# Will this change to a Trainium2 kernel pass its check?

The kernel runs 3 model parts in a row (vitl, musicgen, llama1b) on the 8 cores of one Trainium2 chip. It is written with Tile and Bass and kept as a source tree under src/, which a build step joins into one file. The check builds it, runs it in the instruction-level simulator with the race detector on, and compares the outputs with a reference. The source before the change passes.

## The change

~~~diff
--- a/src/common/attend.py
+++ b/src/common/attend.py
@@ -50,6 +50,7 @@
     nc.tensor.wait_ge(s.act, n.act + 2)
     turn_top(0)
     keyed(1, 0)
+    nc.tensor.wait_ge(s.gp, n.gp)
     nc.tensor.wait_ge(s.dve, n.dve + 5)
     for b in range(NT):
         fold(0, b)
--- a/src/common/consts.py
+++ b/src/common/consts.py
@@ -8,17 +8,27 @@
     ("minus8", [8, 8, 128], BF), ("pick16", [128, 32], BF), ("odd", [128, 2, 32], BF), ("neghalf", [128, 1], FP), ("zeros", [128, 512], BF)])
 assert _END <= arena.STATE
 def diagonal(nc, t, pattern, value):
-    nc.gpsimd.affine_select(t, t, pattern, ALU.not_equal, value, base=0, channel_multiplier=1)
+    return nc.gpsimd.affine_select(t, t, pattern, ALU.not_equal, value, base=0, channel_multiplier=1)
 def build(k, n):
     nc, c, s = k.nc, k.sb, k.s
+    g, v = nc.gpsimd, nc.vector
+    g.memset(c["neghalf"][:], -0.5)
+    g.memset(c["ident"][:], 0.0).then_inc(s.gp, 1)
+    g.wait_ge(s.gp, n.gp + 1)
+    diagonal(nc, c["ident"][:], [[-1, 128]], 1.0).then_inc(s.gp, 1)
+    v.memset(c["zeros"][:], 0.0).then_inc(s.dve, 1)
+    v.memset(c["ones"][:], 1.0)
+    for name in ("q2", "picks", "pick16", "odd", "own"):
+        t = v.memset(c[name][:], 0.0)
+    t.then_inc(s.dve, 1)
+    return n._replace(gp=n.gp + 2, dve=n.dve + 2)
+def build_masks(k, n):
+    nc, c, s = k.nc, k.sb, k.s
     g = nc.gpsimd
-    g.memset(c["ident"][:], 0.0)
-    for name in ("half2", "minus3", "mask_qk", "mask_kq", "sel8", "minus8", "q2"):
+    for name in ("half2", "mask_qk", "mask_kq", "sel8", "minus8", "y0all"):
         g.memset(c[name][:], 0.0)
-    g.memset(c["y0all"][:], 0.0)
-    g.memset(c["neghalf"][:], -0.5).then_inc(s.gp, 1)
+    g.memset(c["minus3"][:], 0.0).then_inc(s.gp, 1)
     g.wait_ge(s.gp, n.gp + 1)
-    g.affine_select(c["ident"][:], c["ident"][:], [[-1, 128]], ALU.not_equal, 1.0, base=0, channel_multiplier=1).then_inc(s.gp, 1)
     diagonal(nc, c["minus3"][:], [[-1, 3], [0, 128]], -1.0)
     diagonal(nc, c["half2"][:], [[-1, 2], [0, 64]], 1.0)
     diagonal(nc, c["minus8"][:], [[-1, 8], [0, 128]], -1.0)
@@ -26,13 +36,7 @@
     for q, name in ((1, "mask_qk"), (-1, "mask_kq")):
         t = g.affine_select(c[name][:], c[name][:], [[-q, 128]], ALU.is_ge, NEG, base=0, channel_multiplier=q)
     t.then_inc(s.gp, 1)
-    v = nc.vector
-    v.memset(c["zeros"][:], 0.0).then_inc(s.dve, 1)
-    v.memset(c["ones"][:], 1.0)
-    for name in ("picks", "pick16", "odd", "own"):
-        t = v.memset(c[name][:], 0.0)
-    t.then_inc(s.dve, 1)
-    return n._replace(gp=n.gp + 3, dve=n.dve + 2)
+    return n._replace(gp=n.gp + 2)
 def build_picks(k, n):
     nc, c, s = k.nc, k.sb, k.s
     v = nc.vector
--- a/src/musicgen/project_cross.py
+++ b/src/musicgen/project_cross.py
@@ -1,10 +1,11 @@
-from src.common import norm_rows, rows
+from src.common import norm_rows, rows, warm
 from src.common.gather import send
 from src.common.sems import M_AG, M_AG2
 from src.musicgen import config as cfg
 def run(k, n):
     nc, s, sb = k.nc, k.s, k.sb
     rows.residual(k, ["hi", "lo"])
+    warm.idle(k, 4)
     nc.tensor.wait_ge(s.dve, n.dve)
     n = rows.project(k, n, "cmix", "m_wco", cfg.WCO, 4)
     src = k.ps[:, rows.BANK, :]
--- a/src/schedule.py
+++ b/src/schedule.py
@@ -26,19 +26,20 @@
         nc.tensor.wait_ge(s.dve, 1)
         warm.idle(k, 24)
         n = v_norm.run(k, n)
+        n = consts.build_masks(k, n)
         stream.vectors(k, nc.gpsimd, v_cfg.VEC_OWN, own_rows(k))
         nc.gpsimd.wait_ge(s.vec[v_cfg.VEC_OWN], 96)
         nc.gpsimd.wait_ge(s.pe, n.pe)
         exchange.tell(k, s.entered, release=[k.sb["x"][:], k.sb["xn"][:]])
         stream.issue(k, w[13:20], after=[(s.pe, n.pe)])
         n = v_attention.run(k, n)
-        stream.issue(k, w[20:23], after=[(s.sent[V_AT], 48)])
+        stream.issue(k, w[20:22], after=[(s.sent[V_AT], 48)])
         n = v_project.run(k, n)
         n = m_source.run(k, n)
-        stream.issue(k, w[23:26], after=[(s.sent[V_AG], 32)])
+        stream.issue(k, w[22:25], after=[(s.sent[V_AG], 32)])
         stream.vectors(k, nc.sync, m_cfg.VEC, m_plan.vectors(k))
         n = v_mlp.run(k, n)
-        stream.issue(k, w[26:27], after=[(s.sent[V_RS], 48)])
+        stream.issue(k, w[25:27], after=[(s.sent[V_RS], 48)])
         n = v_out.run(k, n)
         close(k, n)
     return n
@@ -63,7 +64,7 @@
         outputs.await_rows(k, s.rows[0], s.stored[0])
         stream.issue(k, w[40:45], after=[(s.sent[M_AG2], 32)])
         n = m_mlp.run(k, n)
-        stream.issue(k, w[45:46], after=[(s.sent[M_RS], 48)])
+        stream.issue(k, w[45:48], after=[(s.sent[M_RS], 48)])
         stream.vectors(k, nc.sync, l_cfg.VEC, l_plan.vectors(k))
         n = m_out.run(k, n)
         close(k, n)
@@ -77,7 +78,7 @@
         n = l_norm.gain(k, n)
         nc.gpsimd.wait_ge(s.lh, 16)
         outputs.send(k, "y1", "y1all", s.rows[1], ROWS1)
-        stream.issue(k, w[46:54], after=[(s.sent[ROWS1], outputs.SENT)])
+        stream.issue(k, w[48:54], after=[(s.sent[ROWS1], outputs.SENT)])
         outputs.await_rows(k, s.rows[1], s.stored[1])
         warm.idle(k, 9)
         n = l_gate_up.run(k, n)
--- a/src/vitl/norm_in.py
+++ b/src/vitl/norm_in.py
@@ -1,4 +1,4 @@
-from src.common.shapes import ACT, ALU, D, KT, NT
+from src.common.shapes import ACT, ALU, KT, NT
 from src.vitl import config as cfg
 LEAVE = (0, 1, 1, 0, 1, 1, 0, 1)
 BANKS = (4, 5, 6, 0, 1, 2, 3, 7)
@@ -9,34 +9,31 @@
     x, xn, st, mv, vcol = (sb[c] for c in ("x", "xn", "st_in", "mv_in", "vcol"))
     ident = sb["ident"]
     v, a, g = nc.vector, nc.scalar, nc.gpsimd
-    a.wait_ge(s.load[cfg.X + 2], 16)
-    a.activation(xn[:, 2, :], x[:, 2, :], ACT.Identity, scale=-1.0 / D, accum_out=mv[:, 2, 0:1]).then_inc(s.act, 1)
-    a.wait_ge(s.act, n.act + 1)
-    a.activation(xn[:, 2, :], x[:, 2, :], ACT.Square, bias=mv[:, 2, 0:1], accum_out=mv[:, 2, 1:2]).then_inc(s.act, 1)
-    g.wait_ge(s.act, n.act + 2)
-    g.tensor_scalar(mv[:, 2, 2:3], mv[:, 2, 1:2], 1.0 / D, cfg.EPS, ALU.mult, ALU.add).then_inc(s.gp, 1)
-    g.wait_ge(s.gp, n.gp + 1)
-    g.tensor_tensor(mv[:, 2, 3:4], mv[:, 2, 2:3], sb["neghalf"][:], ALU.pow).then_inc(s.gp, 1)
-    for i in range(2):
+    def norm(i):
+        v.wait_ge(s.gp, n.gp + 2 * i + 2)
+        v.tensor_scalar(xn[:, i, :], x[:, i, :], mv[:, i, 0:1], mv[:, i, 3:4], ALU.subtract, ALU.mult).then_inc(s.dve, 1)
+    for i in range(NT):
+        done = n.dve + (0, 2, 6)[i]
         v.wait_ge(s.load[cfg.X + i], 16)
         v.bn_stats(st[:, i, 0:6], x[:, i, 0:512])
         v.bn_stats(st[:, i, 6:12], x[:, i, 512:1024]).then_inc(s.dve, 1)
-        v.wait_ge(s.dve, n.dve + 2 * i + 1)
+        v.wait_ge(s.dve, done + 1)
         v.bn_aggr(mv[:, i, 0:2], st[:, i, :]).then_inc(s.dve, 1)
-        g.wait_ge(s.dve, n.dve + 2 * i + 2)
+        g.wait_ge(s.dve, done + 2)
         g.tensor_scalar(mv[:, i, 2:3], mv[:, i, 1:2], cfg.EPS, None, ALU.add).then_inc(s.gp, 1)
-        g.wait_ge(s.gp, n.gp + 2 * i + 3)
+        g.wait_ge(s.gp, n.gp + 2 * i + 1)
         g.tensor_tensor(mv[:, i, 3:4], mv[:, i, 2:3], sb["neghalf"][:], ALU.pow).then_inc(s.gp, 1)
-    v.wait_ge(s.pe, n.pe + 1)
-    v.tensor_copy(vcol[:, 0:23], k.ps[:, 7, 384:407]).then_inc(s.dve, 1)
-    for at, i, op in ((2, 2, ALU.add), (4, 0, ALU.subtract), (6, 1, ALU.subtract)):
-        v.wait_ge(s.gp, n.gp + at)
-        v.tensor_scalar(xn[:, i, :], x[:, i, :], mv[:, i, 0:1], mv[:, i, 3:4], op, ALU.mult).then_inc(s.dve, 1)
-    nc.tensor.wait_ge(s.gp, n.gp - 1)
+        if i == 1:
+            v.wait_ge(s.pe, n.pe + 1)
+            v.tensor_copy(vcol[:, 0:23], k.ps[:, 7, 384:407]).then_inc(s.dve, 1)
+            norm(0)
+    norm(1)
+    norm(2)
+    nc.tensor.wait_ge(s.gp, n.gp)
     nc.tensor.wait_ge(s.vec[cfg.VEC_IN], 16 * 6)
     nc.tensor.matmul(k.ps[:, 7, 384:407], lhsT=sb["vp"][:], rhs=ident[:23, :23], start=True, stop=True).then_inc(s.pe, 1)
-    for a_, i in enumerate((2, 0, 1)):
-        nc.tensor.wait_ge(s.dve, n.dve + 6 + a_)
+    for i in range(NT):
+        nc.tensor.wait_ge(s.dve, n.dve + (6, 9, 10)[i])
         for kk in range(KT):
             t = nc.tensor.matmul(k.ps[:, BANKS[kk], 128 * i : 128 * i + 128], lhsT=xn[:, i, 128 * kk : 128 * kk + 128], rhs=ident[:], start=True, stop=True)
         t.then_inc(s.pe, 1)
@@ -48,5 +45,5 @@
             a.activation(sb["hT"][:, kk, :], src, ACT.Identity, bias=bias, scale=gain).then_inc(s.act, 1)
         else:
             v.tensor_scalar(sb["hT"][:, kk, :], src, gain, bias, ALU.mult, ALU.add).then_inc(s.dve, 1)
-    return n._replace(pe=n.pe + 4, act=n.act + 5, dve=n.dve + 13, gp=n.gp + 6)
+    return n._replace(pe=n.pe + 4, act=n.act + 3, dve=n.dve + 15, gp=n.gp + 6)
 
~~~

## Review

Nothing has been printed so far beyond the change itself, which splits consts.build, moves mask building behind v_norm, rewrites norm_in and shifts stream.issue ranges. What does the schedule look like around these calls, and what order do the streams take?

~~~text
$ cat -n src/schedule.py | sed -n '1,80p'
1	from concourse import bass
2	from src.common import consts, exchange, outputs, reduce, stream, warm
3	from src.common.section import close, section
4	from src.common.sems import L_AG, L_FIN, L_RS, M_AG, M_AG2, M_AT, M_RS, MISC, ROWS0, ROWS1, V_AG, V_AT, V_RS
5	from src.common.shapes import HALF, J, NT
6	from src.llama1b import config as l_cfg, down as l_down, gate_up as l_gate_up, norm as l_norm, plan as l_plan
7	from src.musicgen import attention as m_attention, config as m_cfg, cross as m_cross, mlp as m_mlp, norm_in as m_norm
8	from src.musicgen import out as m_out, plan as m_plan, project as m_project, project_cross as m_project_cross, source as m_source
9	from src.vitl import attention as v_attention, config as v_cfg, mlp as v_mlp, norm_in as v_norm, out as v_out, plan as v_plan, project as v_project
10	EXP_LN = "natural_log_exp_and_others"
11	def own_rows(k):
12	    pid = k.nc.gpsimd.partition_id()
13	    x, own = k.io["vitl_x"], k.sb["own"]
14	    return [(own[64 * h + J * i : 64 * h + J * i + J, :], x[bass.ds(pid * J + 128 * i, J), HALF * h : HALF * h + HALF]) for i in range(NT) for h in range(2)]
15	def loads(k):
16	    return stream.check(v_plan.loads(k) + m_plan.loads_source(k) + m_plan.loads(k) + l_plan.loads(k))
17	def vitl(k, n, w):
18	    nc, s = k.nc, k.s
19	    with section(k, "vitl", s.done[0]):
20	        stream.vectors(k, nc.scalar, v_cfg.VEC_IN, v_plan.vectors_in(k))
21	        nc.scalar.preload_act_table_set(EXP_LN)
22	        stream.issue(k, w[0:8])
23	        n = consts.build(k, n)
24	        stream.issue(k, w[8:13])
25	        stream.vectors(k, nc.sync, v_cfg.VEC_MID, v_plan.vectors_mid(k))
26	        nc.tensor.wait_ge(s.dve, 1)
27	        warm.idle(k, 24)
28	        n = v_norm.run(k, n)
29	        stream.vectors(k, nc.gpsimd, v_cfg.VEC_OWN, own_rows(k))
30	        nc.gpsimd.wait_ge(s.vec[v_cfg.VEC_OWN], 96)
31	        nc.gpsimd.wait_ge(s.pe, n.pe)
32	        exchange.tell(k, s.entered, release=[k.sb["x"][:], k.sb["xn"][:]])
33	        stream.issue(k, w[13:20], after=[(s.pe, n.pe)])
34	        n = v_attention.run(k, n)
35	        stream.issue(k, w[20:23], after=[(s.sent[V_AT], 48)])
36	        n = v_project.run(k, n)
37	        n = m_source.run(k, n)
38	        stream.issue(k, w[23:26], after=[(s.sent[V_AG], 32)])
39	        stream.vectors(k, nc.sync, m_cfg.VEC, m_plan.vectors(k))
40	        n = v_mlp.run(k, n)
41	        stream.issue(k, w[26:27], after=[(s.sent[V_RS], 48)])
42	        n = v_out.run(k, n)
43	        close(k, n)
44	    return n
45	def musicgen(k, n, w):
46	    nc, s = k.nc, k.s
47	    with section(k, "musicgen", s.done[1], [(s.stored[0], "y0all")]):
48	        n = m_norm.run(k, n)
49	        reduce.emptied(k, v_cfg.REDUCE)
50	        nc.gpsimd.wait_ge(s.ag[3], 16)
51	        m_source.send(k)
52	        nc.gpsimd.memset(k.sb["y1all"][:], 0.0).then_inc(s.gp, 1)
53	        n = n._replace(gp=n.gp + 1)
54	        stream.issue(k, w[27:34], after=[(s.sent[M_AG], 32)])
55	        n = m_attention.run(k, n)
56	        stream.issue(k, w[34:40], after=[(s.sent[ROWS0], outputs.SENT)])
57	        nc.gpsimd.wait_ge(s.rs[0], 48)
58	        outputs.send(k, "y0", "y0all", s.rows[0], ROWS0)
59	        n = m_project.run(k, n)
60	        n = m_cross.queries(k, n)
61	        n = m_cross.run(k, n)
62	        n = m_project_cross.run(k, n)
63	        outputs.await_rows(k, s.rows[0], s.stored[0])
64	        stream.issue(k, w[40:45], after=[(s.sent[M_AG2], 32)])
65	        n = m_mlp.run(k, n)
66	        stream.issue(k, w[45:46], after=[(s.sent[M_RS], 48)])
67	        stream.vectors(k, nc.sync, l_cfg.VEC, l_plan.vectors(k))
68	        n = m_out.run(k, n)
69	        close(k, n)
70	    return n
71	def llama1b(k, n, w):
72	    nc, s = k.nc, k.s
73	    chunks = range(l_cfg.CHUNKS)
74	    with section(k, "llama1b", s.done[2], [(s.stored[1], "y1all")] + [(s.stored[2 + c], f"y2_{c}") for c in chunks]):
75	        n = l_norm.run(k, n)
76	        reduce.emptied(k, m_cfg.REDUCE)
77	        n = l_norm.gain(k, n)
78	        nc.gpsimd.wait_ge(s.lh, 16)
79	        outputs.send(k, "y1", "y1all", s.rows[1], ROWS1)
80	        stream.issue(k, w[46:54], after=[(s.sent[ROWS1], outputs.SENT)])
~~~

The schedule shows the order: issue w[0:8], consts.build, v_norm.run, then an own-rows load on gpsimd that writes the own tile, tell with x and xn released, and issues by range. What does the current consts.py place and initialise, on which engines and semaphores?

~~~text
$ cat -n src/common/consts.py | sed -n '1,70p'
1	from src.common import arena
2	from src.common.arena import BF, FP
3	from src.common.shapes import ALU, AX, J, NT
4	NEG = -(2.0 ** 100)
5	TABLE, _END = arena.stack(arena.CONSTS, [
6	    ("ident", [128, 128], BF), ("mask_qk", [128, 128], BF), ("mask_kq", [128, 128], BF), ("ones", [128, 64], BF),
7	    ("picks", [128, NT, 64], BF), ("half2", [2, 2, 64], BF), ("sel8", [8, 4, 2, 64], BF), ("minus3", [3, 3, 128], BF),
8	    ("minus8", [8, 8, 128], BF), ("pick16", [128, 32], BF), ("odd", [128, 2, 32], BF), ("neghalf", [128, 1], FP), ("zeros", [128, 512], BF)])
9	assert _END <= arena.STATE
10	def diagonal(nc, t, pattern, value):
11	    nc.gpsimd.affine_select(t, t, pattern, ALU.not_equal, value, base=0, channel_multiplier=1)
12	def build(k, n):
13	    nc, c, s = k.nc, k.sb, k.s
14	    g = nc.gpsimd
15	    g.memset(c["ident"][:], 0.0)
16	    for name in ("half2", "minus3", "mask_qk", "mask_kq", "sel8", "minus8", "q2"):
17	        g.memset(c[name][:], 0.0)
18	    g.memset(c["y0all"][:], 0.0)
19	    g.memset(c["neghalf"][:], -0.5).then_inc(s.gp, 1)
20	    g.wait_ge(s.gp, n.gp + 1)
21	    g.affine_select(c["ident"][:], c["ident"][:], [[-1, 128]], ALU.not_equal, 1.0, base=0, channel_multiplier=1).then_inc(s.gp, 1)
22	    diagonal(nc, c["minus3"][:], [[-1, 3], [0, 128]], -1.0)
23	    diagonal(nc, c["half2"][:], [[-1, 2], [0, 64]], 1.0)
24	    diagonal(nc, c["minus8"][:], [[-1, 8], [0, 128]], -1.0)
25	    diagonal(nc, c["sel8"][:], [[-1, 4], [-4, 2], [0, 64]], 1.0)
26	    for q, name in ((1, "mask_qk"), (-1, "mask_kq")):
27	        t = g.affine_select(c[name][:], c[name][:], [[-q, 128]], ALU.is_ge, NEG, base=0, channel_multiplier=q)
28	    t.then_inc(s.gp, 1)
29	    v = nc.vector
30	    v.memset(c["zeros"][:], 0.0).then_inc(s.dve, 1)
31	    v.memset(c["ones"][:], 1.0)
32	    for name in ("picks", "pick16", "odd", "own"):
33	        t = v.memset(c[name][:], 0.0)
34	    t.then_inc(s.dve, 1)
35	    return n._replace(gp=n.gp + 3, dve=n.dve + 2)
36	def build_picks(k, n):
37	    nc, c, s = k.nc, k.sb, k.s
38	    v = nc.vector
39	    with nc.allow_low_precision("sums of one 1 and zeros"):
40	        for i in range(NT):
41	            v.reduce_sum(c["picks"][:, i, J * i : J * i + J], c["ident"][:].rearrange("p (r j) -> p j r", j=J), axis=AX.X)
42	        v.reduce_sum(c["pick16"][:, :16].rearrange("p (i j) -> p i j", j=8), c["ident"][:].rearrange("p (i r j) -> p i j r", i=2, j=8), axis=AX.X)
43	    for h in range(2):
44	        src = c["ident"][:, 64 * h : 64 * h + 32].rearrange("p (i j o) -> p i j o", i=2, o=2)[:, :, :, 1]
45	        t = v.tensor_copy(c["odd"][:, h, :16].rearrange("p (i j) -> p i j", j=8), src)
46	    t.then_inc(s.dve, 1)
47	    return n._replace(dve=n.dve + 1)
~~~

The schedule change moves load 22 to the issue after V_AG and load 25 to the issue after V_RS. Where do the musicgen loads land?

~~~text
$ cat -n src/musicgen/plan.py | sed -n '1,80p'
1	from src.common import arena
2	from src.common.arena import BF, KB
3	from src.common.plan import LAYERS
4	from src.common.shapes import CORES, D, HALF, KT, NT, OWN
5	from src.common.stream import Load, parts, tiles
6	from src.musicgen import config as cfg
7	WEIGHTS = {
8	    "m_wck": ([128, cfg.MK, 128], BF, 24 * KB), "m_wcv": ([128, cfg.MK, 128], BF, 24 * KB + 1536),
9	    "m_wq": ([128, KT, 128], BF, 27 * KB), "m_wk": ([128, KT, 128], BF, 29 * KB), "m_wv": ([128, KT, 128], BF, 31 * KB),
10	    "m_wo": ([128, D], BF, 33 * KB), "m_wcq": ([128, KT, D], BF, 35 * KB), "m_wco": ([128, KT, D], BF, 51 * KB),
11	    "m_wup": ([128, KT, 512], BF, 67 * KB), "m_wdn": ([128, 4, D], BF, 75 * KB),
12	}
13	OTHERS, END = arena.stack(LAYERS, [
14	    ("mem", [128, 128 * cfg.MK], BF), ("memT", [128, cfg.MK, 128], BF), ("kvmine", [128, 2, 128], BF),
15	    ("kv", [128, CORES, 2, 128], BF), ("cq", [128, CORES, 2, 64], BF), ("cp", [128, CORES, 2, OWN], BF),
16	    ("ctop", [128, CORES], BF), ("ctopT", [CORES, 2, 64], BF), ("crec", [128, CORES, OWN], arena.FP),
17	    ("cmix", [128, CORES * OWN + 16], BF), ("y1all", [128, NT, D], BF)])
18	TABLE = WEIGHTS | OTHERS
19	def loads_source(k):
20	    sb, io = k.sb, k.io
21	    return [Load(cfg.WCK, sb["m_wck"][:], tiles(io["musicgen_w_ck"])), Load(cfg.WCV, sb["m_wcv"][:], tiles(io["musicgen_w_cv"])),
22	            Load(cfg.MEM, sb["mem"][:], io["musicgen_mem"])]
23	def loads(k):
24	    sb, io = k.sb, k.io
25	    some = lambda at, c, count: parts(at, sb["m_w" + c][:], tiles(io["musicgen_w_" + {"dn": "down"}.get(c, c)]), count)
26	    out = [Load(cfg.WQ + j, sb["m_w" + c][:], tiles(io["musicgen_w_" + c])) for j, c in enumerate("qkv")]
27	    out.append(Load(cfg.WO, sb["m_wo"][:], io["musicgen_w_o"]))
28	    return out + some(cfg.WCQ, "cq", 4) + some(cfg.WCO, "co", 4) + some(cfg.WUP, "up", 2) + some(cfg.WDN, "dn", 2)
29	def vectors(k):
30	    io, sb, out = k.io, k.sb, []
31	    for i, c in enumerate("acm"):
32	        gain = io["musicgen_g_" + c].rearrange("(n f) -> n f", n=2)
33	        out += [(sb[f"gain{i + 1}"][64 * h : 64 * h + 64, :], gain[h : h + 1, :].broadcast_to([64, HALF])) for h in range(2)]
34	        out.append((sb[f"shift{i + 1}"][:], io["musicgen_b_" + c].rearrange("(k p) -> k p", p=128)))
35	    return out
~~~

The schedule change also issues w[46] and w[47] after M_RS instead of after ROWS1. Which llama1b loads are these, and where do they land?

~~~text
$ cat -n src/llama1b/plan.py | sed -n '1,80p'
1	from src.common import arena, plan
2	from src.common.arena import BF, FP, KB
3	from src.common.shapes import CORES, HALF, KT
4	from src.common.stream import parts, tiles
5	from src.llama1b import config as cfg
6	WEIGHTS = {
7	    "l_wgate": ([128, 16, 1024], BF, 83 * KB), "l_wup": ([128, 16, 1024], BF, 0), "l_wdn": ([128, 8, 2048], BF, 32 * KB)}
8	FRONT, FRONT_END = arena.stack(plan.LAYERS, [
9	    ("lh", [128, KT, 16], BF), ("lhall", [128, CORES, KT, 16], BF), ("lh0", [128, KT, cfg.OUT], BF), ("lh1", [128, KT, cfg.OUT], BF),
10	    ("sl", [128, 8, cfg.OUT], BF), ("hidT", [128, 8, cfg.OUT], BF), ("fin", [128, HALF], BF)])
11	BACK, BACK_END = arena.stack(plan.TABLE["q2"][2], [("lpart", [128, 2048], BF), *((f"y2_{c}", [128, HALF], BF) for c in range(cfg.CHUNKS))])
12	assert BACK_END <= plan.TABLE["rec"][2]
13	GAIN, END = arena.stack(plan.LAYERS + 21 * KB, [("gv", [16, 128], BF), ("gcol", [128, 16], FP)])
14	TABLE = WEIGHTS | FRONT | BACK | GAIN
15	def loads(k):
16	    sb, io = k.sb, k.io
17	    out = [x for at, name, c in ((cfg.GATE, "l_wgate", "gate"), (cfg.UP, "l_wup", "up")) for x in parts(at, sb[name][:], tiles(io["llama1b_w_" + c]), 8)]
18	    for h in range(2):
19	        cols = slice(1024 * h, 1024 * h + 1024)
20	        out += parts(cfg.DOWN + 4 * h, sb["l_wdn"][:, :, cols], tiles(io["llama1b_w_down"])[:, :, cols], 4)
21	    return out
22	def vectors(k):
23	    return [(k.sb["gv"][:], k.io["llama1b_g_m"].rearrange("(k p) -> k p", p=128))]
~~~

norm_in.run in the change replaces the scalar path for row tile 2 with a vector path for all three. What does the whole current function contain, in particular the waits after the transposes?

~~~text
$ cat -n src/vitl/norm_in.py | sed -n '1,60p'
1	from src.common.shapes import ACT, ALU, D, KT, NT
2	from src.vitl import config as cfg
3	LEAVE = (0, 1, 1, 0, 1, 1, 0, 1)
4	BANKS = (4, 5, 6, 0, 1, 2, 3, 7)
5	def count(k, engine):
6	    return sum(e == engine for e in LEAVE[: k + 1])
7	def run(k, n):
8	    nc, sb, s = k.nc, k.sb, k.s
9	    x, xn, st, mv, vcol = (sb[c] for c in ("x", "xn", "st_in", "mv_in", "vcol"))
10	    ident = sb["ident"]
11	    v, a, g = nc.vector, nc.scalar, nc.gpsimd
12	    a.wait_ge(s.load[cfg.X + 2], 16)
13	    a.activation(xn[:, 2, :], x[:, 2, :], ACT.Identity, scale=-1.0 / D, accum_out=mv[:, 2, 0:1]).then_inc(s.act, 1)
14	    a.wait_ge(s.act, n.act + 1)
15	    a.activation(xn[:, 2, :], x[:, 2, :], ACT.Square, bias=mv[:, 2, 0:1], accum_out=mv[:, 2, 1:2]).then_inc(s.act, 1)
16	    g.wait_ge(s.act, n.act + 2)
17	    g.tensor_scalar(mv[:, 2, 2:3], mv[:, 2, 1:2], 1.0 / D, cfg.EPS, ALU.mult, ALU.add).then_inc(s.gp, 1)
18	    g.wait_ge(s.gp, n.gp + 1)
19	    g.tensor_tensor(mv[:, 2, 3:4], mv[:, 2, 2:3], sb["neghalf"][:], ALU.pow).then_inc(s.gp, 1)
20	    for i in range(2):
21	        v.wait_ge(s.load[cfg.X + i], 16)
22	        v.bn_stats(st[:, i, 0:6], x[:, i, 0:512])
23	        v.bn_stats(st[:, i, 6:12], x[:, i, 512:1024]).then_inc(s.dve, 1)
24	        v.wait_ge(s.dve, n.dve + 2 * i + 1)
25	        v.bn_aggr(mv[:, i, 0:2], st[:, i, :]).then_inc(s.dve, 1)
26	        g.wait_ge(s.dve, n.dve + 2 * i + 2)
27	        g.tensor_scalar(mv[:, i, 2:3], mv[:, i, 1:2], cfg.EPS, None, ALU.add).then_inc(s.gp, 1)
28	        g.wait_ge(s.gp, n.gp + 2 * i + 3)
29	        g.tensor_tensor(mv[:, i, 3:4], mv[:, i, 2:3], sb["neghalf"][:], ALU.pow).then_inc(s.gp, 1)
30	    v.wait_ge(s.pe, n.pe + 1)
31	    v.tensor_copy(vcol[:, 0:23], k.ps[:, 7, 384:407]).then_inc(s.dve, 1)
32	    for at, i, op in ((2, 2, ALU.add), (4, 0, ALU.subtract), (6, 1, ALU.subtract)):
33	        v.wait_ge(s.gp, n.gp + at)
34	        v.tensor_scalar(xn[:, i, :], x[:, i, :], mv[:, i, 0:1], mv[:, i, 3:4], op, ALU.mult).then_inc(s.dve, 1)
35	    nc.tensor.wait_ge(s.gp, n.gp - 1)
36	    nc.tensor.wait_ge(s.vec[cfg.VEC_IN], 16 * 6)
37	    nc.tensor.matmul(k.ps[:, 7, 384:407], lhsT=sb["vp"][:], rhs=ident[:23, :23], start=True, stop=True).then_inc(s.pe, 1)
38	    for a_, i in enumerate((2, 0, 1)):
39	        nc.tensor.wait_ge(s.dve, n.dve + 6 + a_)
40	        for kk in range(KT):
41	            t = nc.tensor.matmul(k.ps[:, BANKS[kk], 128 * i : 128 * i + 128], lhsT=xn[:, i, 128 * kk : 128 * kk + 128], rhs=ident[:], start=True, stop=True)
42	        t.then_inc(s.pe, 1)
43	    a.wait_ge(s.pe, n.pe + 4)
44	    v.wait_ge(s.pe, n.pe + 4)
45	    for kk, engine in enumerate(LEAVE):
46	        gain, bias, src = vcol[:, kk : kk + 1], vcol[:, 8 + kk : 9 + kk], k.ps[:, BANKS[kk], 0:384]
47	        if engine == 0:
48	            a.activation(sb["hT"][:, kk, :], src, ACT.Identity, bias=bias, scale=gain).then_inc(s.act, 1)
49	        else:
50	            v.tensor_scalar(sb["hT"][:, kk, :], src, gain, bias, ALU.mult, ALU.add).then_inc(s.dve, 1)
51	    return n._replace(pe=n.pe + 4, act=n.act + 5, dve=n.dve + 13, gp=n.gp + 6)
~~~

The change adds a wait on s.gp to the tensor engine in attend.py before fold(0, b). What reads the masks in attend.py, on which engine, and behind which waits?

~~~text
$ cat -n src/common/attend.py | sed -n '1,80p'
1	from src.common import qkv
2	from src.common.shapes import ACT, ALU, AX, NT, T, narrow
3	KEYED = ((6, 0, 1), (2, 3, 4))
4	SCALE = 0.125
5	def run(k, n, causal, inputs):
6	    nc, sb, s = k.nc, k.sb, k.s
7	    q2, kT, p, v, top, topT = (sb[c] for c in ("q2", "kT", "p", "v", "top", "topT"))
8	    lo = lambda b: 128 * b if causal else 0
9	    def scores(h, i):
10	        w = 128 * (i + 1) if causal else T
11	        bank = k.ps[:, 3 * h + i, :]
12	        t = nc.tensor.matmul(bank[:, :w], lhsT=q2[:, h, 128 * i : 128 * i + 128], rhs=kT[:, :w], start=True, stop=not causal)
13	        if causal:
14	            t = nc.tensor.matmul(bank[:, 128 * i : w], lhsT=sb["ident"][:], rhs=sb["mask_qk"][:], start=False, stop=True)
15	        t.then_inc(s.pe, 1)
16	    def keyed(h, b):
17	        bank = k.ps[:, KEYED[h][b], :]
18	        nc.tensor.matmul(bank[:, lo(b) : T], lhsT=kT[:, 128 * b : 128 * b + 128], rhs=q2[:, h, lo(b) :], start=True, stop=False)
19	        if causal:
20	            nc.tensor.matmul(bank[:, lo(b) : lo(b) + 128], lhsT=sb["ident"][:], rhs=sb["mask_kq"][:], start=False, stop=False)
21	    def fold(h, b):
22	        bank = k.ps[:, KEYED[h][b], :]
23	        for i in range(lo(b) // 128, NT):
24	            t = nc.tensor.matmul(bank[:, 128 * i : 128 * i + 128], lhsT=sb["minus3"][:, i, :], rhs=topT[:, h, :], start=False, stop=i == NT - 1)
25	        t.then_inc(s.pe, 1)
26	    def turn_top(h):
27	        nc.tensor.transpose(narrow(k, 7)[0:3, 512 + 128 * h : 640 + 128 * h], top[:, h, 0:3], sb["ident"][:]).then_inc(s.pe, 1)
28	    def weigh(h):
29	        H = slice(64 * h, 64 * h + 64)
30	        for b in range(NT):
31	            nc.tensor.wait_ge(s.act, n.act + 3 + 3 * h + b)
32	            nc.tensor.matmul(k.ps[H, 5, lo(b) : T], lhsT=v[:, b, H], rhs=p[:, h, b, lo(b) :], start=b == 0, stop=b == NT - 1)
33	            t = nc.tensor.matmul(k.ps[H, 6, lo(b) : T], lhsT=sb["ones"][:], rhs=p[:, h, b, lo(b) :], start=b == 0, stop=b == NT - 1)
34	        return t
35	    nc.tensor.wait_ge(s.act, n.act)
36	    nc.tensor.wait_ge(s.dve, n.dve)
37	    for h in range(2):
38	        for i in range(NT):
39	            scores(h, i)
40	    qkv.values(k, inputs, n.pe + 6)
41	    nc.tensor.wait_ge(s.act, n.act + 1)
42	    for i in range(NT):
43	        t = nc.tensor.transpose(narrow(k, 7)[:, 128 * i : 128 * i + 128], sb["vT"][:, 128 * i : 128 * i + 128], sb["ident"][:])
44	    t.then_inc(s.pe, 1)
45	    for b in range(NT):
46	        if b:
47	            nc.tensor.wait_ge(s.dve, n.dve + b)
48	        keyed(0, b)
49	    nc.tensor.wait_ge(s.dve, n.dve + 3)
50	    nc.tensor.wait_ge(s.act, n.act + 2)
51	    turn_top(0)
52	    keyed(1, 0)
53	    nc.tensor.wait_ge(s.dve, n.dve + 5)
54	    for b in range(NT):
55	        fold(0, b)
56	    keyed(1, 1)
57	    nc.tensor.wait_ge(s.dve, n.dve + 6)
58	    keyed(1, 2)
59	    nc.tensor.wait_ge(s.dve, n.dve + 7)
60	    turn_top(1)
61	    nc.tensor.wait_ge(s.dve, n.dve + 8)
62	    for b in range(NT):
63	        fold(1, b)
64	    weigh(0)
65	    weigh(1).then_inc(s.pe, 1)
66	    def maxima(h, i):
67	        w = 128 * (i + 1) if causal else T
68	        nc.vector.wait_ge(s.pe, n.pe + 3 * h + i + 1)
69	        nc.vector.reduce_max(top[:, h, i : i + 1], k.ps[:, 3 * h + i, :w], axis=AX.X).then_inc(s.dve, 1)
70	    def topT_out(h):
71	        nc.vector.wait_ge(s.pe, n.pe + 9 + 4 * h)
72	        nc.vector.tensor_copy(topT[:, h, :], narrow(k, 7)[0:3, 512 + 128 * h : 640 + 128 * h]).then_inc(s.dve, 1)
73	    for i in range(NT):
74	        maxima(0, i)
75	    maxima(1, 0)
76	    topT_out(0)
77	    maxima(1, 1)
78	    maxima(1, 2)
79	    topT_out(1)
80	    nc.vector.wait_ge(s.gp, n.gp)
~~~

attend.py reads minus3 in fold at line 24 on nc.tensor; masks, q2 and ident are read in scores and keyed, and nc.vector waits on s.gp at line 80. Hazards so far: q2 now zeroed elsewhere; renumbered gp, dve, act counts; loads 46 and 47 issued against different live tiles. The constants half2, sel8, minus8, minus3 and the masks are now built after v_norm. Which lines in src/ read or write these tiles, and where are own, q2, y0all, neghalf and zeros touched?

~~~text
$ grep -rnE 'half2|minus3|minus8|sel8|mask_qk|mask_kq|y0all|neghalf|"own"|"q2"|"zeros"' src
src/vitl/norm_in.py:19:    g.tensor_tensor(mv[:, 2, 3:4], mv[:, 2, 2:3], sb["neghalf"][:], ALU.pow).then_inc(s.gp, 1)
src/vitl/norm_in.py:29:        g.tensor_tensor(mv[:, i, 3:4], mv[:, i, 2:3], sb["neghalf"][:], ALU.pow).then_inc(s.gp, 1)
src/vitl/project.py:9:    rows.residual(k, ["own"], "v_bo")
src/vitl/plan.py:13:    ("own", [128, HALF], BF), ("vp", [23, 128], BF), ("vcol", [128, 24], FP), ("bup_s", [128, 4], FP),
src/musicgen/cross.py:47:        t = nc.tensor.matmul(keyed(r), lhsT=sb["minus8"][:, r, :], rhs=sb["ctopT"][:, :, :OWN], start=False, stop=r % 4 == 3, skip_group_check=True)
src/schedule.py:13:    x, own = k.io["vitl_x"], k.sb["own"]
src/schedule.py:47:    with section(k, "musicgen", s.done[1], [(s.stored[0], "y0all")]):
src/schedule.py:58:        outputs.send(k, "y0", "y0all", s.rows[0], ROWS0)
src/schedule.py:97:    store(outs[0], "y0all")
src/common/warm.py:3:    z = k.sb["zeros"]
src/common/norm_rows.py:31:    nc.gpsimd.tensor_tensor(mv[low, 3:4], mv[low, 2:3], sb["neghalf"][low, :], ALU.pow).then_inc(s.gp, 1)
src/common/norm_rows.py:33:        nc.tensor.matmul(k.ps[:, 1 + a, 0:256], lhsT=shift, rhs=sb["sel8"][:, 2 * a : 2 * a + 2, :, :].rearrange("q k n l -> q (k n l)"), start=True, stop=False)
src/common/rows.py:10:        nc.tensor.matmul(k.ps[:, BANK, :], lhsT=sb["half2"][:].rearrange("q n l -> q (n l)"), rhs=sb[bias][:], start=False, stop=False)
src/common/consts.py:6:    ("ident", [128, 128], BF), ("mask_qk", [128, 128], BF), ("mask_kq", [128, 128], BF), ("ones", [128, 64], BF),
src/common/consts.py:7:    ("picks", [128, NT, 64], BF), ("half2", [2, 2, 64], BF), ("sel8", [8, 4, 2, 64], BF), ("minus3", [3, 3, 128], BF),
src/common/consts.py:8:    ("minus8", [8, 8, 128], BF), ("pick16", [128, 32], BF), ("odd", [128, 2, 32], BF), ("neghalf", [128, 1], FP), ("zeros", [128, 512], BF)])
src/common/consts.py:16:    for name in ("half2", "minus3", "mask_qk", "mask_kq", "sel8", "minus8", "q2"):
src/common/consts.py:18:    g.memset(c["y0all"][:], 0.0)
src/common/consts.py:19:    g.memset(c["neghalf"][:], -0.5).then_inc(s.gp, 1)
src/common/consts.py:22:    diagonal(nc, c["minus3"][:], [[-1, 3], [0, 128]], -1.0)
src/common/consts.py:23:    diagonal(nc, c["half2"][:], [[-1, 2], [0, 64]], 1.0)
src/common/consts.py:24:    diagonal(nc, c["minus8"][:], [[-1, 8], [0, 128]], -1.0)
src/common/consts.py:25:    diagonal(nc, c["sel8"][:], [[-1, 4], [-4, 2], [0, 64]], 1.0)
src/common/consts.py:26:    for q, name in ((1, "mask_qk"), (-1, "mask_kq")):
src/common/consts.py:30:    v.memset(c["zeros"][:], 0.0).then_inc(s.dve, 1)
src/common/consts.py:32:    for name in ("picks", "pick16", "odd", "own"):
src/common/plan.py:10:    ("q2", [128, 2, T], BF), ("kT", [128, T], BF), ("vT", [128, T], BF), ("v", [128, NT, 128], BF),
src/common/plan.py:15:    ("y0all", [128, NT, D], BF),
src/common/attend.py:7:    q2, kT, p, v, top, topT = (sb[c] for c in ("q2", "kT", "p", "v", "top", "topT"))
src/common/attend.py:14:            t = nc.tensor.matmul(bank[:, 128 * i : w], lhsT=sb["ident"][:], rhs=sb["mask_qk"][:], start=False, stop=True)
src/common/attend.py:20:            nc.tensor.matmul(bank[:, lo(b) : lo(b) + 128], lhsT=sb["ident"][:], rhs=sb["mask_kq"][:], start=False, stop=False)
src/common/attend.py:24:            t = nc.tensor.matmul(bank[:, 128 * i : 128 * i + 128], lhsT=sb["minus3"][:, i, :], rhs=topT[:, h, :], start=False, stop=i == NT - 1)
src/common/qkv.py:41:        leave(k, x, "act", sb["q2"][H, h, :], k.ps[H, Q, :T], 0, H).then_inc(s.act, 1)
src/llama1b/norm.py:31:    nc.gpsimd.tensor_tensor(mv[low, 3:4], mv[low, 4:5], sb["neghalf"][low, :], ALU.pow).then_inc(s.gp, 1)
src/llama1b/plan.py:11:BACK, BACK_END = arena.stack(plan.TABLE["q2"][2], [("lpart", [128, 2048], BF), *((f"y2_{c}", [128, HALF], BF) for c in range(cfg.CHUNKS))])
~~~

The change adds warm.idle(k, 4) in project_cross and a wait on s.gp in attend. What waits on s.load and warm.idle exist in src/, and where are they issued?

~~~text
$ grep -rnE 's\.load\[|warm\.|def (idle|issue|residual|project|tell|await_rows|emptied)' src
src/vitl/norm_in.py:12:    a.wait_ge(s.load[cfg.X + 2], 16)
src/vitl/norm_in.py:21:        v.wait_ge(s.load[cfg.X + i], 16)
src/musicgen/cross.py:11:        nc.tensor.wait_ge(s.load[load % RING], 16 * (load // RING + 1))
src/musicgen/source.py:8:        nc.tensor.wait_ge(s.load[load % RING], 16 * (load // RING + 1))
src/musicgen/attention.py:7:    warm.idle(k, 12)
src/schedule.py:27:        warm.idle(k, 24)
src/schedule.py:82:        warm.idle(k, 9)
src/common/warm.py:2:def idle(k, products, bank=BANK):
src/common/reduce.py:31:def emptied(k, piece):
src/common/outputs.py:20:def await_rows(k, arrived, stored):
src/common/norm_rows.py:34:    warm.idle(k, 6)
src/common/stream.py:10:def issue(k, loads, after=()):
src/common/stream.py:15:            k.nc.sync.wait_ge(k.s.load[n % RING], 16 * (n // RING))
src/common/stream.py:16:        k.nc.sync.dma_start(out=dst, in_=src).then_inc(k.s.load[n % RING], 16)
src/common/mlp.py:7:    warm.idle(k, 11)
src/common/mlp.py:14:                nc.tensor.wait_ge(s.load[load % RING], 16 * (load // RING + 1))
src/common/mlp.py:27:        nc.tensor.wait_ge(s.load[load % RING], 16 * (load // RING + 1))
src/common/mlp.py:42:    warm.idle(k, 8)
src/common/rows.py:5:def residual(k, terms, bias=None):
src/common/rows.py:13:    nc.tensor.wait_ge(s.load[load % RING], 16 * (load // RING + 1))
src/common/rows.py:20:    warm.idle(k, 8)
src/common/rows.py:22:def project(k, n, src, w, first, parts):
src/common/rows.py:25:        nc.tensor.wait_ge(s.load[load % RING], 16 * (load // RING + 1))
src/common/exchange.py:8:def tell(k, sem, release=()):
src/common/qkv.py:34:        nc.tensor.wait_ge(s.load[(x.first + j) % RING], 16 * ((x.first + j) // RING + 1))
src/llama1b/down.py:17:                nc.tensor.wait_ge(s.load[load % RING], 16 * (load // RING + 1))
src/llama1b/norm.py:36:    warm.idle(k, 6)
src/llama1b/gate_up.py:23:                    nc.tensor.wait_ge(s.load[load % RING], 16 * (load // RING + 1))
~~~

stream.issue waits on nc.sync for ring reuse, then queues dma_start per load with RING semaphores. schedule line 49 calls reduce.emptied on gpsimd ahead of the y1all memset whose count attend now waits for. What does emptied wait for, and which engine receives the reductions?

~~~text
$ cat -n src/common/reduce.py | sed -n '1,60p'
1	from src.common import exchange
2	from src.common.sems import RS_SLOTS
3	from src.common.shapes import HALF, NT
4	BANKS = (7, 1, 2, 3, 4, 5)
5	ROUND = NT
6	def send(k, n, piece, which, product):
7	    nc, sb, s = k.nc, k.sb, k.s
8	    for i in range(NT):
9	        for h in range(2):
10	            bank = k.ps[:, BANKS[2 * i + h], :]
11	            product(i, h, bank).then_inc(s.pe, 1)
12	            engine, copy, sem = (nc.vector, nc.vector.tensor_copy, s.dve) if h == 0 else (nc.scalar, nc.scalar.copy, s.act)
13	            engine.wait_ge(s.pe, n.pe + 2 * i + h + 1)
14	            copy(sb["part"][:, i, HALF * h : HALF * h + HALF], bank).then_inc(sem, 1)
15	        nc.gpsimd.wait_ge(s.dve, n.dve + i + 1)
16	        nc.gpsimd.wait_ge(s.act, n.act + i + 1)
17	        slot = (piece + i) % RS_SLOTS
18	        if piece + i >= RS_SLOTS:
19	            nc.gpsimd.wait_ge(s.rs_free, 16 * ((piece + i - RS_SLOTS) // ROUND + 1))
20	        exchange.scatter(k, sb[f"rs{slot}"][:], sb["part"][:, i, :], s.rs[slot], which, "R (S j) c -> S (R j) c")
21	    return n._replace(pe=n.pe + 6, act=n.act + 3, dve=n.dve + 3)
22	def collect(k, n, piece):
23	    nc, sb, s = k.nc, k.sb, k.s
24	    for i in range(NT):
25	        slot = (piece + i) % RS_SLOTS
26	        nc.tensor.wait_ge(s.rs[slot], 16 * ((piece + i) // RS_SLOTS + 1))
27	        for h in range(2):
28	            t = nc.tensor.matmul(k.ps[64 * h : 64 * h + 64, 0, :], lhsT=sb["picks"][:, i, :], rhs=sb[f"rs{slot}"][:, HALF * h : HALF * h + HALF], start=False, stop=i == NT - 1)
29	    t.then_inc(s.pe, 1)
30	    return n._replace(pe=n.pe + 1)
31	def emptied(k, piece):
32	    exchange.tell(k, k.s.rs_free, release=[k.sb[f"rs{(piece + i) % RS_SLOTS}"][:] for i in range(NT)])
~~~

The q2 zeroing now runs on nc.vector; qkv.py line 41 writes q2 on the scalar engine. Which waits stand before that write, and what does qkv add to gp?

~~~text
$ cat -n src/common/qkv.py | sed -n '1,60p'
1	from typing import Any, NamedTuple
2	from src.common.sems import RING
3	from src.common.shapes import ACT, ALU, KT, T, natural
4	Q, K, V = 4, 5, 6
5	class Inputs(NamedTuple):
6	    w: Any
7	    first: int
8	    rhs: Any
9	    order: Any
10	    when: dict
11	    bias: Any = None
12	def products(k, x, j, bank, part):
13	    nc, s = k.nc, k.s
14	    for a in range(KT)[part]:
15	        kk = x.order[a]
16	        if j == 0:
17	            for sem, value in x.when.get(kk, ()):
18	                nc.tensor.wait_ge(sem, value)
19	        src, acc = x.rhs(kk), k.ps[:, bank, :T]
20	        acc = natural(acc) if len(src.shape) > 2 else acc
21	        t = nc.tensor.matmul(acc, lhsT=k.sb[x.w[j]][:, kk, :], rhs=src, start=a == 0, stop=a == KT - 1)
22	    return t
23	def leave(k, x, engine, dst, src, j, rows):
24	    nc = k.nc
25	    if x.bias is None:
26	        return nc.scalar.copy(dst, src) if engine == "act" else nc.vector.tensor_copy(dst, src)
27	    b = x.bias[rows, j : j + 1]
28	    if engine == "act":
29	        return nc.scalar.activation(dst, src, ACT.Identity, bias=b)
30	    return nc.vector.tensor_scalar(dst, src, b, None, ALU.add)
31	def run(k, n, x):
32	    nc, sb, s = k.nc, k.sb, k.s
33	    for j, bank, part in ((0, Q, slice(0, 8)), (1, K, slice(0, 8)), (2, V, slice(0, 4))):
34	        nc.tensor.wait_ge(s.load[(x.first + j) % RING], 16 * ((x.first + j) // RING + 1))
35	        t = products(k, x, j, bank, part)
36	        if j < 2:
37	            t.then_inc(s.pe, 1)
38	    nc.scalar.wait_ge(s.pe, n.pe + 1)
39	    for h in range(2):
40	        H = slice(64 * h, 64 * h + 64)
41	        leave(k, x, "act", sb["q2"][H, h, :], k.ps[H, Q, :T], 0, H).then_inc(s.act, 1)
42	    nc.vector.wait_ge(s.pe, n.pe + 2)
43	    leave(k, x, "dve", sb["kT"][:], k.ps[:, K, :T], 1, slice(0, 128)).then_inc(s.dve, 1)
44	    return n._replace(pe=n.pe + 2, act=n.act + 2, dve=n.dve + 1)
45	def values(k, x, pe):
46	    products(k, x, 2, V, slice(4, 8)).then_inc(k.s.pe, 1)
47	    k.nc.scalar.wait_ge(k.s.pe, pe + 1)
48	    leave(k, x, "act", k.sb["vT"][:], k.ps[:, V, :T], 2, slice(0, 128)).then_inc(k.s.act, 1)
~~~

Loads 46 and 47 now start after M_RS has been sent, in the musicgen section. How does mlp.py order the weight reads and that send, and which bank does it use?

~~~text
$ cat -n src/common/mlp.py | sed -n '1,60p'
1	from src.common import exchange, reduce, warm
2	from src.common.norm_rows import PIECE_TILES
3	from src.common.sems import AG_SLOTS, RING
4	from src.common.shapes import HALF, T, by_token, natural
5	def up(k, n, w, first, parts, piece, leave):
6	    nc, sb, s = k.nc, k.sb, k.s
7	    warm.idle(k, 11)
8	    nc.tensor.wait_ge(s.dve, n.dve)
9	    for a in range(2):
10	        slot = (piece + a) % AG_SLOTS
11	        nc.tensor.wait_ge(s.ag[slot], 16 * ((piece + a) // AG_SLOTS + 1))
12	        if a == 0:
13	            for load in range(first, first + parts):
14	                nc.tensor.wait_ge(s.load[load % RING], 16 * (load // RING + 1))
15	        for m in range(4):
16	            for q, kk in enumerate(PIECE_TILES[a]):
17	                t = nc.tensor.matmul(natural(k.ps[:, 3 + m, :T]), lhsT=sb[w][:, kk, 128 * m : 128 * m + 128],
18	                                     rhs=by_token(sb[f"ag{slot}"][:, :, q, :]), start=a + q == 0, stop=a * q == 3)
19	            if a:
20	                t.then_inc(s.pe, 1)
21	    for m in range(4):
22	        leave(m)
23	    return n._replace(pe=n.pe + 4)
24	def down(k, n, w, first, parts, piece, which, hidden):
25	    nc, sb, s = k.nc, k.sb, k.s
26	    for load in range(first, first + parts):
27	        nc.tensor.wait_ge(s.load[load % RING], 16 * (load // RING + 1))
28	    def one(i, h, m, bank):
29	        return nc.tensor.matmul(bank, lhsT=sb["hid"][:, m, 128 * i : 128 * i + 128], rhs=sb[w][:, m, HALF * h : HALF * h + HALF], start=m == 0, stop=m == 3)
30	    for h in range(2):
31	        for m in range(3):
32	            if h == 0:
33	                nc.tensor.wait_ge(*hidden(m))
34	            one(0, h, m, k.ps[:, reduce.BANKS[h], :])
35	    nc.tensor.wait_ge(*hidden(3))
36	    def product(i, h, bank):
37	        for m in range(3 if i == 0 else 0, 4):
38	            t = one(i, h, m, bank)
39	        return t
40	    after = reduce.send(k, n, piece, which, product)
41	    nc.tensor.wait_ge(s.dve, n.dve + 1)
42	    warm.idle(k, 8)
43	    return after
44	def read(k, n, piece):
45	    k.nc.gpsimd.wait_ge(k.s.pe, n.pe)
46	    exchange.tell(k, k.s.ag_free, release=[k.sb[f"ag{(piece + a) % AG_SLOTS}"][:] for a in range(2)])
~~~

The llama1b plan names its loads GATE, UP and DOWN in parts of 8, 8 and two times 4. Which index is DOWN, and which loads are therefore 46 and 47?

~~~text
$ grep -rnE 'GATE|DOWN|CHUNKS|UP' src/llama1b
src/llama1b/down.py:10:    for c in range(cfg.CHUNKS):
src/llama1b/down.py:13:    for c in range(cfg.CHUNKS):
src/llama1b/down.py:16:            for load in range(cfg.DOWN + 2 * c, cfg.DOWN + 2 * c + 4):
src/llama1b/down.py:27:    for c in range(cfg.CHUNKS):
src/llama1b/config.py:2:GATE, UP, DOWN = 30, 38, 46
src/llama1b/config.py:5:CHUNKS = 4
src/llama1b/plan.py:11:BACK, BACK_END = arena.stack(plan.TABLE["q2"][2], [("lpart", [128, 2048], BF), *((f"y2_{c}", [128, HALF], BF) for c in range(cfg.CHUNKS))])
src/llama1b/plan.py:17:    out = [x for at, name, c in ((cfg.GATE, "l_wgate", "gate"), (cfg.UP, "l_wup", "up")) for x in parts(at, sb[name][:], tiles(io["llama1b_w_" + c]), 8)]
src/llama1b/plan.py:20:        out += parts(cfg.DOWN + 4 * h, sb["l_wdn"][:, :, cols], tiles(io["llama1b_w_down"])[:, :, cols], 4)
src/llama1b/gate_up.py:16:    for up, (w, first) in enumerate((("l_wgate", cfg.GATE), ("l_wup", cfg.UP))):
~~~

DOWN is 46, so loads 46 and 47 write a part of l_wdn, which begins at 32 KB. The sel8 reads (norm_rows line 33) are covered by attend's new wait, because nc.tensor runs vitl attention first. No hazard examined was seen to fire.

## Verdict

1. The change splits the constant build, moves the masks and y0all behind norm_in, normalises all three row tiles on vector, issues some loads earlier or later, and adds an idle.
2. Masks: the old tensor wait for n.gp - 1 did not cover minus3; the new attend wait does, before fold. half2 (rows line 10) and sel8 (norm_rows line 33) follow on tensor. In musicgen n.gp includes y1all, behind ag[3] (schedule 49-53); nothing read there needs that attention's products. No cycle found.
3. norm_in counts: vector increments are 1-4, copy 5, norm(0) 6, statistics 7-8, norms 9-10, five hT writes, so 15. Tensor waits for 6, 9, 10; gp is 2 per tile, 6. ident is ready at the second gp increment, which is n.gp.
4. q2 is zeroed on vector before the dve increments that tensor awaits in norm_in; scalar writes q2 after s.pe (qkv 38-41). y0all is zeroed before gpsimd's tell of entered.
5. Weightiest: loads 46 and 47 write from 32 KB over m_wv, m_wo, m_wcq. sent[M_RS] follows the gpsimd waits at reduce 15-16, behind tensor's earlier reads.
6. The code of exchange.tell (src/common/exchange.py:8) was not opened; that small risk stays open. Likely passes.

Forecast: passes.

## The check

~~~text
tile_stack_vitl_musicgen_llama1b.py: 41 modules, 1251 lines
Relative error of output 0 in the simulator: 3.957e-03
Relative error of output 1 in the simulator: 6.459e-03
Relative error of output 2 in the simulator: 7.745e-03
1 passed
~~~

## What the pass rests on

The check answered that the changed kernel passes, with output errors 3.957e-03, 6.459e-03 and 7.745e-03, but a pass does not show which wait carries it. This patch takes away the gp wait added to attend.py. Does the race detector report the minus3 read in fold without it?

The added nc.tensor.wait_ge(s.gp, n.gp) in src/common/attend.py orders the gpsimd writes of minus3 in consts.build_masks before the tensor reads in fold(0, b). The gp increments that norm_in makes vector wait for come before the mask build, and the vector wait for n.gp stands after topT_out(1), so the vector increments that tensor awaits before fold(0, b) likely carry no order with the mask build. Without the wait the matmul in fold and the affine_select or memset of minus3 should be unordered, whatever their simulated times.

~~~diff
--- a/src/common/attend.py
+++ b/src/common/attend.py
@@ -50,7 +50,6 @@
     nc.tensor.wait_ge(s.act, n.act + 2)
     turn_top(0)
     keyed(1, 0)
-    nc.tensor.wait_ge(s.gp, n.gp)
     nc.tensor.wait_ge(s.dve, n.dve + 5)
     for b in range(NT):
         fold(0, b)
~~~

Likely a data race: RaceCondition between the tensor matmul reading minus3 in fold of src/common/attend.py and the gpsimd write of minus3 in build_masks of src/common/consts.py, during the vitl section.

~~~text
tile_stack_vitl_musicgen_llama1b.py: 41 modules, 1250 lines
E   concourse.bass_interp.WorkerRaceCondition: Worker process crashed during simulation: 1 (exit code 1), 2 (exit code 1), 3 (exit code 1), 4 (exit code 1), 5 (exit code 1), 6 (exit code 1), 7 (exit code 1), 8 (exit code 1)
E   Worker 1 raised bass_rust.RaceCondition: Single-core race (core 0)
E   READ(timed_kernel/minus3_101) without proper synchronization with prior op WRITE(timed_kernel/minus3_101) which is Pool instruction #22, but this READ is only synchronized with Pool instructions through #14.
E   Prior Instruction I-354 :  PL TensorScalarAffineSelect out=[dt.bfloat16@timed_kernel/minus3_101_set:[[384, 3], [1, 384]]] in=[R[Pool_val_-1082130432_355], dt.bfloat16@timed_kernel/minus3_101_set:[[384, 3], [1, 384]]] base=0 pattern=[[-1, 3], [0, 128]] channel_multiplier=1 compare_op=AluOpType.not_equal fill_value=nan  layer=timed_kernel
E   Current Instruction I-462 :  PE Matmult wait:S[dve]>=23 out=[dt.float32@banks_set+3072:[[4096, 128], [1, 128]]] in=[dt.bfloat16@timed_kernel/topT_130_set:[[256, 3], [1, 128]], dt.bfloat16@timed_kernel/minus3_101_set:[[384, 3], [1, 128]]] start_tensor_calc=False stop_tensor_calc=False tile_size=(32, 128) tile_position=(0, 0)  layer=timed_kernel
E   Prior WRITE AP: PhysicalAccessPattern(ap=[[384, 3], [1, 384]], offset=0, dtype=dt.bfloat16, dynamic_ap_info=None, memref='timed_kernel/minus3_101', memsetref='timed_kernel/minus3_101_set', shape_register=None, bass_ap=None)
E   Current READ AP: PhysicalAccessPattern(ap=[[384, 3], [1, 128]], offset=0, dtype=dt.bfloat16, dynamic_ap_info=None, memref='timed_kernel/minus3_101', memsetref='timed_kernel/minus3_101_set', shape_register=None, bass_ap=None)
E   Shadow view of prior WRITE:158
E   Shadow view of current READ:231
E   Prior Instruction Traceback:
E     File "test_sim_stack_vitl_musicgen_llama1b.py", line 1161, in test_tile_stack_vitl_musicgen_llama1b
E       _rtest()
E     File "test_sim_stack_vitl_musicgen_llama1b.py", line 867, in test_tile_stack_vitl_musicgen_llama1b
E       _ret = tile_stack_vitl_musicgen_llama1b_kernel(tc, ins, outs)
E     File "src/main.py:20, in tile_stack_vitl_musicgen_llama1b_kernel
E       schedule__run(common_shapes__Kit(tc, nc, common_sems__allocate(tc), sb, arena.psum, io), common_shapes__Counts(), outs)
E     File "src/schedule.py:96, in schedule__run
E       n = schedule__vitl(k, n, w)
E     File "src/schedule.py:29, in schedule__vitl
E       n = common_consts__build_masks(k, n)
E     File "src/common/consts.py:32, in common_consts__build_masks
E       common_consts__diagonal(nc, c["minus3"][:], [[-1, 3], [0, 128]], -1.0)
E     File "src/common/consts.py:11, in common_consts__diagonal
E       return nc.gpsimd.affine_select(t, t, pattern, common_shapes__ALU.not_equal, value, base=0, channel_multiplier=1)
E   Current Instruction Traceback:
E     File "test_sim_stack_vitl_musicgen_llama1b.py", line 1161, in test_tile_stack_vitl_musicgen_llama1b
E       _rtest()
E     File "test_sim_stack_vitl_musicgen_llama1b.py", line 867, in test_tile_stack_vitl_musicgen_llama1b
E       _ret = tile_stack_vitl_musicgen_llama1b_kernel(tc, ins, outs)
E     File "src/main.py:20, in tile_stack_vitl_musicgen_llama1b_kernel
E       schedule__run(common_shapes__Kit(tc, nc, common_sems__allocate(tc), sb, arena.psum, io), common_shapes__Counts(), outs)
E     File "src/schedule.py:96, in schedule__run
E       n = schedule__vitl(k, n, w)
E     File "src/schedule.py:35, in schedule__vitl
E       n = vitl_attention__run(k, n)
E     File "src/vitl/attention.py:11, in vitl_attention__run
E       n = common_attend__run(k, n, False, x)
E     File "src/common/attend.py:55, in common_attend__run
E       fold(0, b)
E     File "src/common/attend.py:24, in fold
E       t = nc.tensor.matmul(bank[:, 128 * i : 128 * i + 128], lhsT=sb["minus3"][:, i, :], rhs=topT[:, h, :], start=False, stop=i == common_shapes__NT - 1)
E   caused by RuntimeError: in instruction I-462: OpDebugInfo(OpDebugInfoData { op_name: None, tensorizer_id: None, filename: Some("tile_stack_vitl_musicgen_llama1b.py"), lineno: Some(602), bass_funcname: Some("common_attend__run.<locals>.fold"), kernel_name: Some("test_tile_stack_vitl_musicgen_llama1b:timed_kernel"), 
E   (The other workers' errors are in this exception's `raised`, and on stderr.)
1 failed
~~~

## Why

The change moves the build of minus3 on gpsimd behind norm_in's gp increments, and in src/common/attend.py tensor now waits for s.gp at n.gp before fold(0, b) reads that tile. With this wait the kernel passed. Without it, worker 1 reported RaceCondition: the read of minus3 in fold was synchronized only through Pool instruction #14, while the affine_select writing it was #22. These two runs isolate this wait alone; the moved loads, the idle products and the new norm counts were not tested separately.

In these versions, minus3 was ordered where tensor's waits, direct or through vector, reached a gp increment made after its build, as before the change and in the version that passed; where they reached only gp increments made ahead of the build, the read raced.

Read before the verdict: src/schedule.py:1-80, src/common/consts.py:1-70, src/musicgen/plan.py:1-80, src/llama1b/plan.py:1-80, src/vitl/norm_in.py:1-60, src/common/attend.py:1-80, src/common/reduce.py:1-60, src/common/qkv.py:1-60, src/common/mlp.py:1-60.
